# Will this change to a Trainium2 kernel pass its check?

The kernel runs 3 model parts in a row (gemma1b, dsv2, olmo1) on the 8 cores of one Trainium2 chip. It is written with Tile and Bass and kept as a source tree under src/, which a build step joins into one file. The check builds it, runs it in the instruction-level simulator with the race detector on, and compares the outputs with a reference. The source before the change passes.

## The change

~~~diff
--- a/src/dsv2/inputs.py
+++ b/src/dsv2/inputs.py
@@ -15,18 +15,20 @@
 def load_tiles(k, name, k0, k1, after=()):
     out = {"w_q": "d_wq_raw", "w_lift": "d_lift", "w_o": "d_wo"}[name]
     k.m.setdefault(("loaded", out), []).append(k.stream.load(k.sb[out][:, k0:k1, :], tiles(k.ins[f"dsv2_{name}"], k0, k1), after))
-def load_up(k, name, *starts, after=()):
+def load_up(k, name, *starts, after=(), ahead=None):
     for k0 in starts:
         out = k.sb[f"d_{name}"][:, FF * k0 : FF * (k0 + 4)].rearrange("p (c m n) -> p c m n", m=2, n=FF)
-        k.m.setdefault(f"d_{name}", []).append(k.stream.load(out, row_pairs(k.ins[f"dsv2_w_{name}"], k0 // 2, k0 // 2 + 2), after))
+        src, step = row_pairs(k.ins[f"dsv2_w_{name}"], k0 // 2, k0 // 2 + 2), 1 if ahead else 2
+        pairs = [(out[:, c : c + step], src[:, c : c + step]) for c in range(0, 2, step)]
+        k.m.setdefault(f"d_{name}", []).append(k.stream.pieces(pairs, after, ahead=ahead))
 def zero_down(k):
     for rows in (slice(32, 64), slice(64, 128)):
         k.pool.wait(k.pool.last)
         k.m["d_down zeros"] = k.pool.done(k.nc.gpsimd.memset(k.sb["d_down"][rows, 5, :], 0.0))
-def load_down(k, after):
+def load_down(k, after=()):
     for j in range(6):
         rows = 128 if j < 5 else HIDDEN[5][1]
         src = k.ins["dsv2_w_down"][128 * j : 128 * j + rows, :]
         ready = [after, k.m["folded"], k.m["d_down zeros"], k.m["d_prob", 1, 1] if j == 4 else None]
-        k.m.setdefault("d_down", []).append(k.stream.load(k.sb["d_down"][0:rows, j, :], src, ready, run=1024))
+        k.m.setdefault(("d_down", j // 3), []).append(k.stream.load(k.sb["d_down"][0:rows, j, :], src, ready, run=1024, ahead=3))
 
--- a/src/dsv2/mlp.py
+++ b/src/dsv2/mlp.py
@@ -38,9 +38,9 @@
 def down(k, g, n, bank, parts=(0, 1)):
     sb, (i, quad) = k.sb, divmod(n, 2)
     y = k.banks.acc(bank, 128, 512).rearrange("p (s c) -> p s c", s=4)
-    k.pe.wait(k.m["d_down"], k.banks.free[bank] if parts[0] == 0 else None)
+    k.pe.wait(k.banks.free[bank] if parts[0] == 0 else None)
     for part in parts:
-        k.pe.wait(k.m["d_hid", g, part])
+        k.pe.wait(k.m["d_down", part], k.m["d_hid", g, part])
         for j in range(3 * part, 3 * part + 3):
             w = sb["d_down"][:, j, :].rearrange("p (s i c) -> p i s c", s=8, i=2)[:, i, 4 * quad : 4 * quad + 4, :]
             t = mm(k, y, sb[f"d_hid{g}"][:, j, :], w, j == 0, j == 5, mark=j == 3 * part + 2)
--- a/src/dsv2/plan.py
+++ b/src/dsv2/plan.py
@@ -29,6 +29,6 @@
     row("D", 1024, ("d_a", [128, FF + PAD], BF))
     row("D", 3584, ("y1_tok", [128, 2, 256], BF), *((f"d_hid{g}", [128, 6, EACH], BF) for g in range(GROUPS)), ("x2b", [128, 2, 256], BF))
     row("D", 7680, ("y1f", [48, 256], BF))
-    for name, place_ in (("src0", 12800), ("src1", 17408), ("dst0", 8704), ("dst1", 32768)):
+    for name, place_ in (("src0", 27136), ("src1", 17408), ("dst0", 8704), ("dst1", 32768)):
         row("D", place_, (f"d_y_{name}", [128, 8, 2, EACH], BF))
 
--- a/src/olmo1/plan.py
+++ b/src/olmo1/plan.py
@@ -9,9 +9,9 @@
     row("D", 36864, ("o_v1", [128, 16, 128], BF))
     row("D", 21504, ("o_v2", [128, 16, 128], BF))
     row("D", 50368, ("o_wo", [128, 16, 256], BF))
-    at = row("D", 27168, ("o_e", [96, 128], F32), ("o_qk", [128, 4, 48], BF),
+    at = row("D", 13312, ("o_e", [96, 128], F32), ("o_qk", [128, 4, 48], BF),
              ("o_vT", [128, 96], F32), ("o_q", [128, 96], BF), ("o_qxk", [128, 96], F32))
-    assert at <= 31232
+    assert at <= 17408
     row("D", 8704, ("o_pb", [96, 1024], BF), ("o_pT", [128, 8, 96], BF))
     row("D", 25632, ("o_cg", [128, 16, 48], BF))
     row("D", 31232, ("o_s", [128, 96], F32))
--- a/src/phases/dsv2.py
+++ b/src/phases/dsv2.py
@@ -11,11 +11,10 @@
     if sent == "kvT":
         inputs.load_tiles(k, "w_o", 0, 16, k.m["kvT", 0].ready)
         inputs.load_up(k, "gate", 8, 12)
-    elif sent == "d_mix":
-        inputs.load_up(k, "up", 0, after=[k.m["d_mix", 0].read, k.m["w parts", 1].read])
+        inputs.load_up(k, "up", 0, 4, after=k.m["w parts", 1].read, ahead=2)
     else:
-        inputs.load_up(k, "up", 4, 8, 12, after=k.m["xg", 0].read)
-        inputs.load_down(k, k.m["d_mix", 1].read)
+        inputs.load_up(k, "up", 8, 12, after=k.m["xg", 0].read)
+        inputs.load_down(k)
 def projections(k, g, banks):
     project.rotary(k, g, banks[0])
     for part, bank in zip((2, 0), banks[1:]):
@@ -58,7 +57,6 @@
     project.query(k, 1, 1, banks[3])
     for h in (0, 1):
         attend.mix(k, 0, h, h)
-    stream_behind(k, "d_mix")
     take_projections(k, 1, banks, (7, 2))
     for g in (0, 1):
         finish.spread_rows(k, g)
@@ -86,10 +84,9 @@
         attend.turn_probs(k, 1, h, bank)
     for h, bank in ((0, 6), (1, 7)):
         attend.mix(k, 1, h, bank)
-    stream_behind(k, "mixes")
+    stream_behind(k, "xg")
     act_tables.use(k, "exp tanh")
     g_mlp.down_part(k, 2, 1, 1, True)
-    out.seed(k, 1, 4)
     g_mlp.down_part(k, 2, 2, 5, False)
     finish.turn_all_rows(k, 0, (6, 7))
     finish.turn_all_rows(k, 1, (6, 7))
--- a/src/phases/last.py
+++ b/src/phases/last.py
@@ -10,17 +10,14 @@
     mlp.up(k, 0, 0, 1)
     mlp.hidden(k, 0, 0)
     for n in range(3):
-        inputs.load_keys(k, n, k.m["up done", 2])
+        inputs.load_keys(k, n, k.m["up done", 2], 5)
+    project.prepare(k)
     mlp.up(k, 0, 1, 0)
     mlp.turn_hidden(k, 0, 0, True)
-    out.w_o(k, 1, 4)
-    out.take(k, 1, 4)
-    mlp.up(k, 0, 1, 1, 0, 4)
-    out.send(k, 1, 4, 5)
-    mlp.up(k, 0, 1, 1, 4)
+    mlp.up(k, 0, 1, 1)
     mlp.hidden(k, 0, 1)
-    stream_for_olmo1(k)
     banks = (6, 7, 4, 5)
+    out.seed(k, 1, 0)
     for n in (0, 1):
         mlp.down(k, 0, n, banks[n], (0,))
     mlp.turn_hidden(k, 0, 1, False)
@@ -29,60 +26,66 @@
     for n in range(4):
         mlp.down(k, 0, n, banks[n], (1,))
     mlp.send_first(k)
-    finish.start(k, 2, 6)
-    finish.late_scale(k, 7)
+    out.w_o(k, 1, 0)
+    stream_for_olmo1(k)
+    out.take(k, 1, 0)
+    turn_keys(k, (6,), 0, on_act=True)
+    out.send(k, 1, 0, 3)
 def stream_for_olmo1(k):
     for i in range(3):
-        inputs.load_projection(k, i, [k.m["rows", "y0_0"], k.m["rows", "y0_1"], k.m["down 1", 2], k.m["seeded", 1]])
+        inputs.load_projection(k, i, [k.m["rows", "y0_0"], k.m["rows", "y0_1"], k.m["down 1", 2], k.m["seeded", 1]], 5)
     for part in (0, 1):
-        inputs.load_values(k, part, [k.m["query", 1, 1], k.m["kn", 1, 1], k.m["d_v", 1]])
+        inputs.load_values(k, part, [k.m["query", 1, 1], k.m["kn", 1, 1], k.m["d_v", 1]], 5)
     for part in (2, 3):
-        inputs.load_values(k, part, k.m["d_out", 1])
+        inputs.load_values(k, part, k.m["d_out", 1], 5)
 def second_group(k):
-    project.prepare(k)
+    turn_keys(k, (7, 4, 5, 6), 1, 2, 3, 4)
+    finish.start(k, 2, 1)
+    turn_keys(k, (7, 4), 5, 6)
+    finish.late_scale(k, 2)
+    mlp.first_rows(k, 5, 6)
+    project.send(k)
+    turn_keys(k, (7, 4), 7, 8)
+    finish.late_end(k, 2)
+    turn_keys(k, (5, 6, 7), 9, 10, 11)
     out.scales(k, 1)
+    finish.turn_rows(k, 2, (4, 5))
+    for part in (4, 5):
+        inputs.load_values(k, part, [k.m["y0 read"], k.m["y", 2].read], 5)
     mlp.up(k, 1, 0, 0)
-    finish.late_end(k, 5)
-    finish.turn_rows(k, 2, (6, 7))
-    for part in (4, 5):
-        inputs.load_values(k, part, [k.m["y0 read"], k.m["y", 2].read])
     mlp.up(k, 1, 0, 1)
     mlp.hidden(k, 1, 0)
-    mlp.first_rows(k, 7, 6)
-    project.send(k)
+    mlp.rows(k, 0, 6)
+def olmo1(k):
+    project.center(k, 4)
     mlp.up(k, 1, 1, 0)
+    project.token_scales(k, 4)
     mlp.turn_hidden(k, 1, 0, True)
+    project.project(k, 5)
+    project.spread_scales(k, 4)
     mlp.up(k, 1, 1, 1)
     mlp.hidden(k, 1, 1)
     inputs.load_wo(k, [k.m["d_up", 1, 1, 1], k.m["d_mix", 1].read])
-    turn_keys(k, (4, 5), 0, 1)
-    mlp.turn_hidden(k, 1, 1, True)
-    turn_keys(k, (6, 7, 4, 5), 2, 3, 4, 5, 6, 7, 8)
-    mlp.rows(k, 0, 6)
-def olmo1(k):
-    project.center(k, 4)
-    turn_keys(k, (7, 5), 9, 10, on_act=True)
-    project.token_scales(k, 4)
-    mlp.down(k, 1, 0, 0)
-    project.project(k, 5)
-    project.spread_scales(k, 4)
-    mlp.down(k, 1, 1, 1)
     project.rotate(k, 4, 5)
-    turn_keys(k, (7,), 11)
-    mlp.down(k, 1, 2, 2)
+    mlp.down(k, 1, 0, 6, (0,))
+    mlp.down(k, 1, 1, 7, (0,))
     for name in ("y0_0", "y0_1", "y0_2"):
         k.finished.output(k.sp, name)
     attend.scores(k, 0, 96, 4)
-    attend.turn_scores(k, 4, 5, 6)
-    attend.softmax(k, 5, 6)
-    mlp.down(k, 1, 3, 3)
-    attend.turn_probs(k, (5, 7), 6)
+    mlp.turn_hidden(k, 1, 1, True)
+    attend.turn_scores(k, 4, 5, 2)
+    attend.softmax(k, 5, 2)
+    for n, bank in ((0, 6), (1, 7)):
+        mlp.down(k, 1, n, bank, (1,))
+    attend.turn_probs(k, (5, 3), 2)
+    mlp.down(k, 1, 2, 6)
     attend.mix(k, 0, 4)
     attend.mix(k, 1, 4)
-    mlp.rows(k, 1, 6, (0,))
-    warm(k, 3, 4)
+    mlp.down(k, 1, 3, 7)
+    mlp.rows(k, 1, 0, (0,))
+    warm(k, 3, 1)
     o_out.w_o(k, 4)
-    mlp.rows(k, 1, 7, (1,))
+    mlp.rows(k, 1, 0, (1,))
 def dsv2_mlp_and_olmo1(k):
     first_group(k)
     second_group(k)
~~~

## Review

In src/phases/last.py, what is the order of mlp, project, turn_keys and out calls before the change, and which banks does each one take?

~~~text
$ cat -n src/phases/last.py | sed -n '1,80p'
1	from src.common.warm import warm
2	from src.dsv2 import mlp, out
3	from src.gemma1b import finish
4	from src.olmo1 import attend, inputs, project
5	from src.olmo1 import out as o_out
6	from src.phases.keys import turn_keys
7	def first_group(k):
8	    out.scales(k, 0)
9	    mlp.up(k, 0, 0, 0)
10	    mlp.up(k, 0, 0, 1)
11	    mlp.hidden(k, 0, 0)
12	    for n in range(3):
13	        inputs.load_keys(k, n, k.m["up done", 2])
14	    mlp.up(k, 0, 1, 0)
15	    mlp.turn_hidden(k, 0, 0, True)
16	    out.w_o(k, 1, 4)
17	    out.take(k, 1, 4)
18	    mlp.up(k, 0, 1, 1, 0, 4)
19	    out.send(k, 1, 4, 5)
20	    mlp.up(k, 0, 1, 1, 4)
21	    mlp.hidden(k, 0, 1)
22	    stream_for_olmo1(k)
23	    banks = (6, 7, 4, 5)
24	    for n in (0, 1):
25	        mlp.down(k, 0, n, banks[n], (0,))
26	    mlp.turn_hidden(k, 0, 1, False)
27	    for n in (2, 3):
28	        mlp.down(k, 0, n, banks[n], (0,))
29	    for n in range(4):
30	        mlp.down(k, 0, n, banks[n], (1,))
31	    mlp.send_first(k)
32	    finish.start(k, 2, 6)
33	    finish.late_scale(k, 7)
34	def stream_for_olmo1(k):
35	    for i in range(3):
36	        inputs.load_projection(k, i, [k.m["rows", "y0_0"], k.m["rows", "y0_1"], k.m["down 1", 2], k.m["seeded", 1]])
37	    for part in (0, 1):
38	        inputs.load_values(k, part, [k.m["query", 1, 1], k.m["kn", 1, 1], k.m["d_v", 1]])
39	    for part in (2, 3):
40	        inputs.load_values(k, part, k.m["d_out", 1])
41	def second_group(k):
42	    project.prepare(k)
43	    out.scales(k, 1)
44	    mlp.up(k, 1, 0, 0)
45	    finish.late_end(k, 5)
46	    finish.turn_rows(k, 2, (6, 7))
47	    for part in (4, 5):
48	        inputs.load_values(k, part, [k.m["y0 read"], k.m["y", 2].read])
49	    mlp.up(k, 1, 0, 1)
50	    mlp.hidden(k, 1, 0)
51	    mlp.first_rows(k, 7, 6)
52	    project.send(k)
53	    mlp.up(k, 1, 1, 0)
54	    mlp.turn_hidden(k, 1, 0, True)
55	    mlp.up(k, 1, 1, 1)
56	    mlp.hidden(k, 1, 1)
57	    inputs.load_wo(k, [k.m["d_up", 1, 1, 1], k.m["d_mix", 1].read])
58	    turn_keys(k, (4, 5), 0, 1)
59	    mlp.turn_hidden(k, 1, 1, True)
60	    turn_keys(k, (6, 7, 4, 5), 2, 3, 4, 5, 6, 7, 8)
61	    mlp.rows(k, 0, 6)
62	def olmo1(k):
63	    project.center(k, 4)
64	    turn_keys(k, (7, 5), 9, 10, on_act=True)
65	    project.token_scales(k, 4)
66	    mlp.down(k, 1, 0, 0)
67	    project.project(k, 5)
68	    project.spread_scales(k, 4)
69	    mlp.down(k, 1, 1, 1)
70	    project.rotate(k, 4, 5)
71	    turn_keys(k, (7,), 11)
72	    mlp.down(k, 1, 2, 2)
73	    for name in ("y0_0", "y0_1", "y0_2"):
74	        k.finished.output(k.sp, name)
75	    attend.scores(k, 0, 96, 4)
76	    attend.turn_scores(k, 4, 5, 6)
77	    attend.softmax(k, 5, 6)
78	    mlp.down(k, 1, 3, 3)
79	    attend.turn_probs(k, (5, 7), 6)
80	    attend.mix(k, 0, 4)
~~~

The diff shows tiles d_y_src0 and o_e moved in region D. Which other tiles does src/dsv2/plan.py place in D, and at which offsets?

~~~text
$ cat -n src/dsv2/plan.py | sed -n '1,60p'
1	from src.common.kit import BF, F32
2	from src.dsv2.config import EACH, FF, GROUPS, PAD
3	def place(k):
4	    row = k.sb.row
5	    row("C", 0, ("pair_gains", [9, 256], BF))
6	    row("C", 0, ("d_wq", [128, 9, 384], BF), ("d_wkv", [128, 9, 192], BF), ("d_lift", [128, 4, 512], BF), ("d_wo", [128, 16, 256], BF),
7	        ("d_down", [128, 6, 2048], BF))
8	    at = row("C", 24704, ("d_wq_raw", [128, 16, 384], BF), ("d_wkv_raw", [128, 16, 192], BF))
9	    assert at <= k.sb.at["d_down"] + 5 * 4096
10	    row("A", 0, ("d_gate", [128, 16 * FF], BF), ("d_up", [128, 16 * FF], BF))
11	    at = row("D", 43712, *((f"yr{h}", [128, 8, 11, 16], BF) for h in (0, 1)),
12	             *((f"kvT{h}", [128, 512], BF) for h in (0, 1)), *((f"kv_src{h}", [128, 64], BF) for h in (0, 1)),
13	             *((f"k_raw{h}", [128, 128], BF) for h in (0, 1)))
14	    at = row("D", at, ("qn", [128, 2, 256], BF), ("q_raw", [128, 256], BF), ("q_rot", [128, 256], BF), ("d_t1", [128, 128], F32),
15	        ("d_t2", [128, 128], F32), ("d_cosT", [128, 256], BF), ("d_sinT", [128, 256], BF), ("d_mix_src", [128, 2, 128], BF),
16	        ("k_rot", [128, 256], BF), ("kn", [128, 2, 256], BF), ("fold", [128, 384], F32))
17	    assert k.sb.at["fold"] == 58304 and at <= 60096
18	    row("D", 56768, ("fold2", [128, 384], F32))
19	    row("D", 60096, ("x2", [128, 2, 256], F32))
20	    row("D", 0, ("lat_sq0", [128, 4, 128], BF), ("lat_r0", [128, 128], F32), ("d_prob0", [128, 2, 128], F32), ("d_probn0", [128, 2, 128], BF),
21	        ("d_probT0", [128, 2, 128], BF), ("d_v", [128, 2, 256], BF), ("d_mix0", [128, 8, 2, 128], BF))
22	    row("D", 8704, ("lat_sq1", [128, 4, 128], BF), ("lat_r1", [128, 128], F32), ("d_probn1", [128, 2, 256], BF), ("d_probT1", [128, 2, 256], BF))
23	    row("D", 13312, ("d_mix1", [128, 8, 2, 128], BF))
24	    row("D", 49344, ("xg1", [128, 8, 258], BF))
25	    row("C", 41088, ("d_prob1", [128, 2, 256], F32))
26	    row("D", 27136, ("xg0", [128, 8, 258], BF), ("xg_src", [128, 2, 258], BF))
27	    row("D", 2560, ("x2_sq", [128, 2, 256], BF))
28	    row("D", 42176, ("d_th", [128, 384], F32))
29	    row("D", 1024, ("d_a", [128, FF + PAD], BF))
30	    row("D", 3584, ("y1_tok", [128, 2, 256], BF), *((f"d_hid{g}", [128, 6, EACH], BF) for g in range(GROUPS)), ("x2b", [128, 2, 256], BF))
31	    row("D", 7680, ("y1f", [48, 256], BF))
32	    for name, place_ in (("src0", 12800), ("src1", 17408), ("dst0", 8704), ("dst1", 32768)):
33	        row("D", place_, (f"d_y_{name}", [128, 8, 2, EACH], BF))
~~~

The diff moves the row that starts with o_e from 27168 to 13312. Which tiles does src/olmo1/plan.py place in D around 13312 to 17408 and around 27136?

~~~text
$ cat -n src/olmo1/plan.py | sed -n '1,40p'
1	from src.common.kit import BF, F32
2	def place(k):
3	    row = k.sb.row
4	    row("B", 0, ("o_kT", [128, 96, 128], BF), ("o_w", [128, 3, 16, 256], BF))
5	    at = row("C", 0, ("o_v0", [128, 64, 128], BF), ("o_c", [128, 16, 48], BF), ("o_sq", [128, 16, 48], BF), ("o_mix", [128, 8, 2, 48], BF))
6	    assert at <= 22656
7	    row("A", 44160, ("y1T", [128, 8, 2, 48], BF))
8	    row("D", 46016, ("y1_first", [128, 2, 48], BF))
9	    row("D", 36864, ("o_v1", [128, 16, 128], BF))
10	    row("D", 21504, ("o_v2", [128, 16, 128], BF))
11	    row("D", 50368, ("o_wo", [128, 16, 256], BF))
12	    at = row("D", 27168, ("o_e", [96, 128], F32), ("o_qk", [128, 4, 48], BF),
13	             ("o_vT", [128, 96], F32), ("o_q", [128, 96], BF), ("o_qxk", [128, 96], F32))
14	    assert at <= 31232
15	    row("D", 8704, ("o_pb", [96, 1024], BF), ("o_pT", [128, 8, 96], BF))
16	    row("D", 25632, ("o_cg", [128, 16, 48], BF))
17	    row("D", 31232, ("o_s", [128, 96], F32))
~~~

The diff makes mlp.down wait on d_down per part. Which tiles and waits do up, hidden, turn_hidden, down and first_rows use in src/dsv2/mlp.py?

~~~text
$ cat -n src/dsv2/mlp.py | sed -n '1,80p'
1	import concourse.bass as bass
2	from src.common.kit import ACT, ALU
3	from src.common.ops import act_copy, activate, copy, mm, stt, tt, turn
4	from src.dsv2.config import FF, PAD, PARTS
5	BANKS = ((0, 2), (1, 3))
6	FIRST = 48
7	def pad_hidden(k):
8	    k.pool.wait(k.m["d_prob", 0, 0], k.m["d_prob", 0, 1])
9	    k.m["d_zeros"] = k.pool.done(k.nc.gpsimd.memset(k.sb["d_a"][:, FF : FF + PAD], 0.0))
10	def up(k, g, part, which, k0=0, k1=16):
11	    sb, w, bank, (h0, n) = k.sb, ("d_gate", "d_up")[which], BANKS[part][which], PARTS[part]
12	    k.pe.wait(k.m[w][0], k.m["xg", g], k.banks.free[bank] if k0 == 0 else None)
13	    for kt in range(k0, k1):
14	        k.pe.wait(k.m[w][kt // 4])
15	        t = mm(k, k.banks.acc(bank, 128, n), sb[f"xg{g}"][:, kt // 2, 128 * (kt % 2) : 128 * (kt % 2) + 128],
16	               sb[w][:, FF * kt + h0 : FF * kt + h0 + n], kt == 0, kt == 15, mark=kt == k1 - 1)
17	    k.m["d_up", g, part, which] = t
18	def hidden(k, g, part):
19	    sb, (gate, up_), (h0, n) = k.sb, BANKS[part], PARTS[part]
20	    a, th = sb["d_a"][:, h0 : h0 + n], sb["d_th"][:, 0:n]
21	    k.act.wait(k.m["d_up", g, part, 0], k.m["x2_half", g], k.m.get("d_th free"))
22	    t = activate(k, th, k.banks.acc(gate, 128, n), ACT.Tanh, scale=sb[f"x2_half{g}"][:])
23	    k.dve.wait(t, k.m["turned", 0, part] if g else None)
24	    s = k.banks.free[gate] = k.m["d_th free"] = stt(k.dve, a, th, 1.0, k.banks.acc(gate, 128, n), ALU.add, ALU.mult)
25	    k.dve.wait(s, k.m["d_up", g, part, 1], k.m["x2_square", g])
26	    k.m["d_hid rows", g, part] = k.banks.free[up_] = stt(k.dve, a, k.banks.acc(up_, 128, n), sb[f"x2_square{g}"][:], a, ALU.mult, ALU.mult)
27	def turn_hidden(k, g, part, on_act):
28	    sb, bank = k.sb, BANKS[part][0]
29	    k.pe.wait(k.m["d_hid rows", g, part], k.m["d_zeros"], k.banks.free[bank])
30	    for j in range(3):
31	        at = 128 * (3 * part + j)
32	        t = turn(k, k.banks.turn(bank, 128, 128, 128 * j), sb["d_a"][:, at : at + 128], k.c["ident"], mark=j == 2)
33	    k.m["turned", g, part] = t
34	    out, src = sb[f"d_hid{g}"][:, 3 * part : 3 * part + 3, :], k.banks.turn(bank, 128, 384).rearrange("p (j t) -> p j t", j=3)
35	    lane = k.act if on_act else k.dve
36	    lane.wait(t)
37	    k.m["d_hid", g, part] = k.banks.free[bank] = act_copy(k, out, src) if on_act else copy(k.dve, out, src)
38	def down(k, g, n, bank, parts=(0, 1)):
39	    sb, (i, quad) = k.sb, divmod(n, 2)
40	    y = k.banks.acc(bank, 128, 512).rearrange("p (s c) -> p s c", s=4)
41	    k.pe.wait(k.m["d_down"], k.banks.free[bank] if parts[0] == 0 else None)
42	    for part in parts:
43	        k.pe.wait(k.m["d_hid", g, part])
44	        for j in range(3 * part, 3 * part + 3):
45	            w = sb["d_down"][:, j, :].rearrange("p (s i c) -> p i s c", s=8, i=2)[:, i, 4 * quad : 4 * quad + 4, :]
46	            t = mm(k, y, sb[f"d_hid{g}"][:, j, :], w, j == 0, j == 5, mark=j == 3 * part + 2)
47	    if parts[-1] == 0:
48	        return
49	    src, dst = sb[f"d_y_src{g}"], sb[f"d_y_dst{g}"]
50	    lane, out = (k.dve, k.act)[n % 2], src[:, 4 * quad : 4 * quad + 4, i, :]
51	    lane.wait(t)
52	    e = k.banks.free[bank] = act_copy(k, out, y) if n % 2 else copy(k.dve, out, y)
53	    k.m["d_y part", g, n] = e
54	    if g and quad:
55	        after = [k.m["d_y part", g, n - 1], e, k.m["y1T"]]
56	        k.m["d_y", g, i] = [k.exchange.scatter(dst[:, :, i, :], src[:, :, i, :], "R p S c -> S p R c", after=after)]
57	def send_first(k):
58	    src, dst, word = k.sb["d_y_src0"], k.sb["d_y_dst0"], "R p S i c -> S p R i c"
59	    after = [*(k.m["d_y part", 0, n] for n in range(4)), k.m["d_mix", 1]]
60	    sends = [k.exchange.scatter(dst[rows], src[rows], word, after=after) for rows in (slice(0, FIRST), slice(FIRST, 128))]
61	    k.m["d_y first"], k.m["d_y", 0, 0], k.m["d_y", 0, 1] = sends[0], sends, sends
62	def _sums(k, g, bank, tokens, tiles):
63	    count = tiles[-1] + 1 - tiles[0]
64	    y = k.banks.acc(bank, tokens, 128 * count)
65	    for r in range(8):
66	        t = mm(k, y, k.c["ident"][0:tokens, 0:tokens], k.sb[f"d_y_dst{g}"][0:tokens, r, tiles[0] : tiles[-1] + 1, :], r == 0, r == 7, mark=r == 7)
67	    return y, t
68	def first_rows(k, bank, turn_bank):
69	    sb = k.sb
70	    k.pe.wait(k.m["d_y first"], k.banks.free[bank])
71	    y, t = _sums(k, 0, bank, FIRST, (0, 1))
72	    k.dve.wait(t, k.m["x2", 0])
73	    a = k.banks.free[bank] = tt(k.dve, sb["y1f"][:], y, sb["x2"][0:FIRST, 0, :], ALU.add)
74	    k.pe.wait(a, k.banks.free[turn_bank])
75	    for m in (0, 1):
76	        t = turn(k, k.banks.turn(turn_bank, 128, FIRST, FIRST * m), sb["y1f"][:, bass.ds(m, 128, step=2)], k.c["ident"][0:FIRST, 0:FIRST], mark=m == 1)
77	    k.dve.wait(t)
78	    k.m["y1 first"] = k.banks.free[turn_bank] = copy(k.dve, sb["y1_first"][:], k.banks.turn(turn_bank, 128, 2 * FIRST).rearrange("p (m t) -> p m t", m=2))
79	def rows(k, g, bank, tiles=(0, 1)):
80	    sb, cols = k.sb, slice(128 * tiles[0], 128 * tiles[-1] + 128)
~~~

The diff reorders center, prepare, send, token_scales and rotate. What does each of them read, write and wait on in src/olmo1/project.py?

~~~text
$ cat -n src/olmo1/project.py | sed -n '1,80p'
1	from src.common.kit import ALU, BF, F32, X
2	from src.common.norms import column_sums, over_tiles, over_tokens, pooled_end, pooled_start, squares
3	from src.common.ops import copy, mm, stt, ts, tt
4	def prepare(k):
5	    sb, dve = k.sb, k.dve
6	    temp = sb.tiny("o_rot_t", [128, 128], F32)
7	    dve.wait(k.m["tables"], k.m["gains"])
8	    a = ts(dve, temp[:], k.c["ident"], k.g["cos"], ALU.mult)
9	    dve.wait(a)
10	    k.m["o_rot"] = stt(dve, sb.tiny("o_rot", [128, 128], BF)[:], k.c["swap128"], k.g["sin"], temp[:], ALU.mult, ALU.add)
11	    mask = sb.tiny("o_mask", [96, 8], F32)
12	    by_slot = k.c["ident"][0:96, 0:96].rearrange("p (h m j) -> p j h m", h=2, j=4)
13	    k.m["o_mask"] = dve.done(k.nc.vector.tensor_reduce(out=mask[:].rearrange("p (j h) -> p j h", h=2), in_=by_slot, axis=X, op=ALU.add))
14	    k.pool.wait(k.pool.last)
15	    k.m["ones_f"] = k.pool.done(k.nc.gpsimd.memset(sb.tiny("ones_f", [128, 1], F32)[:], 1.0))
16	def send(k):
17	    k.m["y1T"] = k.exchange.gather(k.sb["y1T"][:].rearrange("p r m t -> p r (m t)"), k.sb["y1_first"][:].rearrange("p m t -> p (m t)"), "R p f -> S p R f",
18	                                     after=[k.m["y1 first"]])
19	def center(k, bank):
20	    sb, y = k.sb, k.sb["y1T"][:].rearrange("p r m t -> p (r m) t")
21	    mean, t = column_sums(k, bank, [y[:, j, :] for j in range(16)], sb["over2048"][:], [k.m["y1T"], k.m["over2048"]])
22	    k.dve.wait(k.m["y1T"], t)
23	    k.m["o_cg"], k.m["o_sq"] = [], []
24	    for i in (slice(0, 8), slice(8, 16)):
25	        c = k.banks.free[bank] = tt(k.dve, sb["o_c"][:, i, :], y[:, i, :], over_tiles(mean, 8), ALU.subtract)
26	        k.dve.wait(c)
27	        k.m["o_cg"].append(tt(k.dve, sb["o_cg"][:, i, :], sb["o_c"][:, i, :], over_tokens(k.g["o_a"][:, i], 48), ALU.mult))
28	        k.m["o_sq"].append(squares(k, sb["o_c"][:, i, :], c, sb["o_sq"][:, i, :]))
29	def project(k, bank):
30	    out = k.banks.acc(bank, 128, 288).rearrange("p (t b) -> p t b", t=6)
31	    k.pe.wait(k.banks.free[bank], k.m["eps"])
32	    mm(k, k.banks.acc(bank, 128, 288), k.sb["ones"][:], k.sb["zero"][:].to_broadcast([128, 288]), True, False)
33	    for piece in (0, 1):
34	        k.pe.wait(k.m["o_cg"][piece], [k.m["o_w", i][2 * piece : 2 * piece + 2] for i in range(3)])
35	        for part in range(6):
36	            for j in range(8 * piece, 8 * piece + 8):
37	                t = mm(k, out[:, part, :], k.sb["o_w"][:, part // 2, j, 128 * (part % 2) : 128 * (part % 2) + 128], k.sb["o_cg"][:, j, :],
38	                       False, part == 5 and j == 15, mark=j == 15)
39	    k.m["o_qkv"] = t
40	def token_scales(k, bank):
41	    k.m["o_total"] = pooled_start(k, k.sb["o_sq"][:], k.m["o_sq"], k.sb.tiny("o_total", [48, 1], F32)[:], 2048, bank)
42	def spread_scales(k, bank):
43	    scale, t = pooled_end(k, k.sb["o_total"][:], k.m["o_total"], bank)
44	    k.dve.wait(t)
45	    k.m["o_scale"] = k.banks.free[bank] = copy(k.dve, k.sb.tiny("o_scale", [128, 48], F32)[:], scale)
46	def rotate(k, bank, qkv_bank):
47	    sb, dve = k.sb, k.dve
48	    qkv = k.banks.acc(qkv_bank, 128, 288).rearrange("p (t b) -> p t b", t=6)
49	    dve.wait(k.m["o_qkv"], k.m["o_scale"])
50	    a = tt(dve, sb["o_qk"][:], qkv[:, 0:4, :], over_tiles(sb["o_scale"][:], 4), ALU.mult)
51	    k.m["o_vT"] = k.banks.free[qkv_bank] = tt(dve, sb["o_vT"][:].rearrange("p (h b) -> p h b", h=2), qkv[:, 4:6, :], over_tiles(sb["o_scale"][:], 2), ALU.mult)
52	    k.pe.wait(a, k.m["o_rot"], k.banks.free[bank])
53	    rot = k.banks.acc(bank, 128, 192)
54	    t = mm(k, rot, sb["o_rot"][:], sb["o_qk"][:].rearrange("p a b -> p (a b)"), True, True, mark=True)
55	    dve.wait(t)
56	    k.m["o_q"] = copy(dve, sb["o_q"][:], rot[:, 0:96])
57	    dve.wait(k.m["o_q"])
58	    k.m["o_qxk"] = k.banks.free[bank] = tt(dve, sb["o_qxk"][:], sb["o_q"][:], rot[:, 96:192], ALU.mult)
~~~

The prior lines showed o_cg at 25632 with 16 times 48 times 2 bytes, ending at 27168, while moved d_y_src0 starts at 27136: 32 bytes may be shared. Which gemma1b tiles lie in D and A?

~~~text
$ cat -n src/gemma1b/plan.py | sed -n '1,50p'
1	from src.common.kit import BF, F32
2	from src.gemma1b.config import EACH, FF, GROUPS, KT, OWN, PAD
3	BLOCK = 8704
4	def place(k):
5	    row = k.sb.row
6	    row("A", 0, ("x_tok", [128, 3, 1152], BF), ("xT", [128, 9, 384], BF), ("w_k", [128, 9, 256], BF), ("w_v", [128, 9, 256], BF),
7	        ("w_q", [128, 9, 256], BF), ("w_o", [128, 2, 1152], BF),
8	        *((f"w_{way}{a}", [128 - 64 * a, 1152], BF) for way in ("src", "dst") for a in (0, 1)))
9	    row("B", 0, ("w_gate", [128, KT * FF + PAD], BF), ("w_up", [128, KT * FF + PAD], BF), ("w_down", [128, 7, 1152], BF))
10	    row("B", 24576, *((f"y0_side{g}", [128, KT, 128], BF) for g in (0, 1)))
11	    row("D", 43712, ("y0_rows0", [128, 1152], BF))
12	    row("D", 58560, ("y0_rows1", [128, 768], BF))
13	    row("D", 59840, ("pairs", [128, 64], BF), ("pairs8", [64, 32], BF))
14	    k.sb.tiny("y0_rows2", [128, 384], BF)
15	    row("C", 22656, ("junk", [128, 3, 1152], BF), ("x48", [48, 1152], BF))
16	    at = row("D", 0, ("mask", [128, 2, 384], BF), ("cos", [128, 3, 128], BF), ("sin", [128, 3, 128], BF), ("head_gains", [1, 512], BF),
17	             ("ck", [128, 3, 256], F32), ("sk", [128, 3, 256], F32), ("cq", [128, 2, 256], F32), ("sq", [128, 2, 256], F32),
18	             ("kT", [128, 2, 384], BF), ("qT", [128, 2, 192], BF), ("v", [128, 3, 256], BF), ("t1", [128, 2, 256], F32),
19	             ("t2", [128, 2, 256], F32), ("kr", [128, 3, 256], BF), ("prob", [128, 2, 384], F32), ("probn", [128, 2, 384], BF),
20	             ("probT", [128, 3, 192], BF))
21	    at = row("D", at, ("mixT", [128, 2, 192], BF), ("cos_q", [128, 2, 128], BF), ("sin_q", [128, 2, 128], BF))
22	    assert at <= 32768
23	    at = row("D", 32768, ("xo", [128, KT, OWN], BF), ("x1", [128, KT, OWN], F32), ("nsq", [128, KT, OWN], BF), ("yg", [128, KT, OWN], F32))
24	    for g in range(GROUPS):
25	        at = row("D", at, (f"h_src{g}", [128, KT, EACH], BF), (f"yr_src{g}", [128, KT + 2, EACH], BF))
26	    at = row("D", at, ("y0_tok", [16, 1152], BF))
27	    assert at <= 43712
28	    for g in range(GROUPS):
29	        row("D", BLOCK * g + 4096, (f"y_src{g}", [128, 1152], BF), (f"y_dst{g}", [128, 1152], BF))
30	    row("D", BLOCK * 2, ("hT2", [128, 8, KT, EACH], BF), ("hid2", [128, 7, 128], BF), ("gate2", [128, 7, 128], BF))
31	    at = row("D", 43712, *((f"hT{g}", [128, 8, KT, EACH], BF) for g in (0, 1)), *((f"hid{g}", [128, 7, 128], BF) for g in (0, 1)),
32	             ("act1", [128, 2, 128], BF))
33	    assert at <= 58304
~~~

Where in src are the classes and marks defined?

~~~text
$ grep -rnE 'class |def (scatter|gather|wait|done|output|mark|_send|acc|turn|tiny)|EACH =|FF =|GROUPS|PARTS =|BLOCK =|OWN =|KT =|PAD =|HIDDEN =' src
src/olmo1/config.py:3:GROUPS, BY_DVE = 12, 5
src/olmo1/attend.py:3:from src.olmo1.config import BY_DVE, GROUPS, PAIRS, SCALE, slot
src/olmo1/attend.py:8:def turn_scores(k, s_bank, bank, new_bank):
src/olmo1/attend.py:46:def turn_probs(k, banks, new_bank):
src/olmo1/attend.py:65:    for g in range(8, GROUPS) if part else range(8):
src/olmo1/keys.py:2:def turn_part(k, n, bank, on_act):
src/gemma1b/config.py:1:TOKENS, D, HEAD, FF = 384, 1152, 256, 864
src/gemma1b/config.py:2:KT = 9
src/gemma1b/config.py:3:OWN = 48
src/gemma1b/config.py:7:HIDDEN = [(128 * j, min(128, FF - 128 * j)) for j in range(7)]
src/gemma1b/config.py:8:PAD = 128 * 7 - FF
src/gemma1b/config.py:9:PARTS = ((0, 512), (512, FF))
src/gemma1b/config.py:10:GROUPS, EACH = 3, 16
src/gemma1b/inputs.py:5:from src.gemma1b.config import FF, GROUPS, HIDDEN, KT, PAD, PARTS, WINDOW
src/gemma1b/inputs.py:35:    k.m["x48"] = [k.stream.load(x48[16 * g : 16 * g + 16, :], x[bass.ds(k.sp_pid * 16 + 128 * g, 16), :]) for g in range(GROUPS)]
src/gemma1b/turn_x.py:7:def turn_tile(k, kt):
src/gemma1b/turn_x.py:21:def turn_rest(k, n, bank):
src/gemma1b/plan.py:2:from src.gemma1b.config import EACH, FF, GROUPS, KT, OWN, PAD
src/gemma1b/plan.py:3:BLOCK = 8704
src/gemma1b/plan.py:24:    for g in range(GROUPS):
src/gemma1b/plan.py:28:    for g in range(GROUPS):
src/gemma1b/finish.py:52:def turn_all_rows(k, g, banks):
src/gemma1b/finish.py:58:def turn_rows(k, g, banks):
src/gemma1b/attend.py:16:def turn_probs(k, a, bank):
src/gemma1b/qkv.py:56:def turn_rotated(k, what, i, slot):
src/phases/attention.py:35:def turn_and_project_keys(k):
src/phases/keys.py:2:def turn_keys(k, banks, *parts, on_act=False):
src/common/finished.py:1:class Finished:
src/common/finished.py:6:    def output(self, lane, name):
src/common/finished.py:13:    def done(self):
src/common/kit.py:14:class Kit:
src/common/arena.py:5:class Arena:
src/common/arena.py:21:    def tiny(self, name, shape, dtype):
src/common/banks.py:2:class Banks:
src/common/banks.py:7:    def acc(self, b, n, cols, first=0):
src/common/banks.py:9:    def turn(self, b, n, cols, first=0):
src/common/stream.py:6:class Stream:
src/common/lanes.py:1:class Mark:
src/common/lanes.py:4:class Lane:
src/common/lanes.py:9:    def done(self, inst):
(61 lines in all)
~~~

Calls to finish.start, late_scale, late_end and turn_rows change place and bank. What does src/gemma1b/finish.py read, write and wait on in each?

~~~text
$ cat -n src/gemma1b/finish.py | sed -n '1,80p'
1	from src.common.kit import ALU, F32, I32
2	from src.common.norms import over_tiles, pooled_end, pooled_start, squares, token_scale
3	from src.common.ops import act_copy, copy, tt, turn
4	from src.gemma1b.config import D, EACH, KT
5	from src.gemma1b.mlp import total
6	from src.gemma1b.out import norm_end, norm_room, norm_start, own
7	def start(k, g, bank):
8	    y, ready = total(k, g, bank)
9	    k.banks.free[bank] = norm_start(k, g, y, ready, k.g["g_m2"])
10	def y0_of(k, g):
11	    return k.sb[f"yr_src{g}"][:, 0:9, :]
12	def end(k, g, bank):
13	    sb, y = k.sb, y0_of(k, g)
14	    a = norm_end(k, g, bank)
15	    k.dve.wait(a)
16	    sq, yg = norm_room(k, g)
17	    k.m["y0b", g] = tt(k.dve, y, yg, sb["x1"][:, :, own(g)], ALU.add)
18	    k.m["y0 sq", g] = squares(k, y, k.m["y0b", g], sq)
19	def late_scale(k, bank):
20	    k.m["late scale"] = pooled_start(k, norm_room(k, 2)[0], k.m["norm sq", 2], k.sb["n_total"][:], D, bank)
21	def late_end(k, bank):
22	    sb, yg = k.sb, norm_room(k, 2)[1]
23	    scale, t = pooled_end(k, sb["n_total"][:], k.m["late scale"], bank)
24	    k.dve.wait(k.m["norm gained", 2], t)
25	    a = k.banks.free[bank] = tt(k.dve, yg, yg, over_tiles(scale, KT), ALU.mult)
26	    k.dve.wait(a)
27	    k.m["y0b", 2] = tt(k.dve, y0_of(k, 2), yg, sb["x1"][:, :, own(2)], ALU.add)
28	def scale(k, g, bank):
29	    sb, src = k.sb, k.sb[f"yr_src{g}"]
30	    ones = [sb["twos"][:] if kt < 7 else sb["ones"][:] for kt in range(KT)]
31	    ready = [k.m["y0 sq", g], k.m["twos"]]
32	    scale = src.bitcast(F32)[:].rearrange("p a b -> p (a b)")[:, 72:88]
33	    k.m["y0 scale", g] = token_scale(k, norm_room(k, g)[0], ready, scale, 2048, bank, ones)
34	def send(k, g):
35	    sb, src = k.sb, k.sb[f"yr_src{g}"]
36	    k.m["yr", g] = k.exchange.gather(sb[f"yr{g}"].bitcast(I32)[:].rearrange("p r a b -> p r (a b)"), src.bitcast(I32)[:].rearrange("p a b -> p (a b)"),
37	                                      "R p f -> S p R f", after=[k.m["y0 scale", g], k.m["y0b", g]])
38	def _turn(k, n, src, outs, banks):
39	    done = []
40	    for b, k0, k1, out in ((banks[0], 0, 6, outs[0]), (banks[1], 6, 9, outs[1])):
41	        k.pe.wait(k.banks.free[b])
42	        for kt in range(k0, k1):
43	            t = turn(k, k.banks.turn(b, n, 128, 128 * (kt - k0)), src[:, kt, :], k.c["ident"], mark=kt == k1 - 1)
44	        k.act.wait(t)
45	        e = k.banks.free[b] = act_copy(k, out, k.banks.turn(b, n, 128 * (k1 - k0)))
46	        done.append(e)
47	    return done
48	def spread_rows(k, g):
49	    k.pool.wait(k.m["yr", g], k.m["up done", 2], k.pool.last)
50	    out = k.sb[f"y0_side{g}"][:].rearrange("p k (r t) -> p r k t", r=8)
51	    k.m["y0 side", g] = copy(k.pool, out, k.sb[f"yr{g}"][:, :, 0:9, :])
52	def turn_all_rows(k, g, banks):
53	    sb = k.sb
54	    k.pe.wait(k.m["y0 side", g])
55	    k.act.wait(k.m["y0 side", g], k.m["k_rot", 1], k.m["q_rot", 1])
56	    outs = (sb["y0_rows1"][:], sb["y0_rows2"][:]) if g else (sb["y0_rows0"][:, 0:768], sb["y0_rows0"][:, 768:1152])
57	    k.m["rows", f"y0_{g}"] = _turn(k, 128, sb[f"y0_side{g}"], outs, banks)
58	def turn_rows(k, g, banks):
59	    sb = k.sb
60	    k.pe.wait(k.m["y0b", g])
61	    done = _turn(k, EACH, y0_of(k, g), (sb["y0_tok"][:, 0:768], sb["y0_tok"][:, 768:1152]), banks)
62	    k.m["rows", "y0_2"] = k.exchange.gather(k.rows["y0_2"][:, :, :], sb["y0_tok"][:], after=done)
63	    k.m["y0 read"] = k.m["rows", "y0_2"].read
~~~

In finish.py late_end reads x1 and yg, and x1 at 33632 to 35360 lies inside d_y_dst1 at 32768 to 36864; late_end now follows project.send. finish.py calls norm_start, norm_end and norm_room from src/gemma1b/out.py. Which bytes does norm_room give for group 2, and which waits does norm_start make?

~~~text
$ cat -n src/gemma1b/out.py | sed -n '1,75p'
1	from src.common.kit import ALU, F32
2	from src.common.norms import over_tiles, over_tokens, pooled_end, pooled_start, squares, token_scale
3	from src.common.ops import act_copy, copy, mm, tt
4	from src.gemma1b.attend import ROWS
5	from src.gemma1b.config import D, EACH, KT, OWN
6	def partial(k, a, banks):
7	    sb, n, src = k.sb, ROWS[a], k.sb[f"w_src{a}"]
8	    k.pe.wait(k.m["mixT", a], k.m["w_o"])
9	    parts = []
10	    for c, bank in enumerate(banks):
11	        k.pe.wait(k.banks.free[bank])
12	        cols, y = slice(384 * c, 384 * c + 384), k.banks.acc(bank, n, 384)
13	        for half in (0, 1):
14	            t = mm(k, y, sb["mixT"][:, half, 128 * a : 128 * a + n], sb["w_o"][:, half, cols], half == 0, half == 1, mark=half == 1)
15	        lane = k.act if c == 1 else k.dve
16	        lane.wait(t)
17	        e = k.banks.free[bank] = act_copy(k, src[:, cols], y) if c == 1 else copy(k.dve, src[:, cols], y)
18	        parts.append(e)
19	    k.m["w parts", a] = k.exchange.scatter(sb[f"w_dst{a}"][:], src[:], "R (S q) c -> S (R q) c", after=parts)
20	def over_heads(k, a, bank):
21	    k.pe.wait(k.m["w parts", a], k.m["heads16"], k.m["heads8"], k.banks.free[bank])
22	    n = ROWS[a] // 8
23	    out = k.banks.acc(bank, 128, 2 * KT * n).rearrange("p (r k t) -> p k r t", r=2, k=KT)
24	    for m in range(KT):
25	        t = mm(k, out[:, m], k.sb[f"w_dst{a}"][:, 128 * m : 128 * m + 128], k.sb["heads8" if a else "heads16"][:], True, True, mark=m == KT - 1)
26	    k.m["y_attn", a] = t
27	def own(g):
28	    return slice(EACH * g, EACH * g + EACH)
29	def norm_room(k, g):
30	    return k.sb["nsq"][:, :, own(g)], k.sb["yg"][:, :, own(g)]
31	def norm_start(k, g, y, ready, gain):
32	    sq, yg = norm_room(k, g)
33	    a = k.m["norm sq", g] = squares(k, y, ready, sq)
34	    k.dve.wait(a, k.m["gains"])
35	    k.m["norm gained", g] = tt(k.dve, yg, y, over_tokens(gain, EACH), ALU.mult)
36	    return k.m["norm gained", g]
37	def norm_end(k, g, bank):
38	    (sq, yg), scale = norm_room(k, g), k.sb["n_scale"][:, own(g)]
39	    c = token_scale(k, sq, k.m["norm sq", g], scale, D, bank)
40	    k.dve.wait(k.m["norm gained", g], c)
41	    return tt(k.dve, yg, yg, over_tiles(scale, KT), ALU.mult)
42	def _natural(x, count):
43	    return x.rearrange("p k (g t r) -> p g k t r", g=count, r=2)
44	def _gain_first(k, a, y_bank):
45	    sb, first, count = k.sb, 2 * a, 2 - a
46	    cols = slice(EACH * first, EACH * (first + count))
47	    y = k.banks.acc(y_bank, 128, 2 * KT * 8 * count).rearrange("p (r k g t) -> p g k t r", r=2, k=KT, g=count)
48	    sq = [squares(k, y[:, i], k.m["y_attn", a], _natural(sb["nsq"][:, :, cols], count)[:, i]) for i in range(count)]
49	    gain = k.g["g_a2"].unsqueeze(2).unsqueeze(3).to_broadcast([128, KT, EACH // 2, 2])
50	    k.dve.wait(sq, k.m["gains"])
51	    for i in range(count):
52	        out = _natural(sb["yg"][:, :, cols], count)[:, i]
53	        k.m["norm gained", first + i] = k.banks.free[y_bank] = tt(k.dve, out, y[:, i], gain, ALU.mult)
54	    return sq, cols
55	def first_norm(k, y_bank, bank):
56	    sq, cols = _gain_first(k, 0, y_bank)
57	    scale = k.sb.tiny("n_scale", [128, OWN], F32)[:, cols]
58	    k.m["scale1"] = token_scale(k, k.sb["nsq"][:, :, cols], sq, scale, D, bank)
59	def second_start(k, g, scale=None, ready=None):
60	    sb, t, (_, yg) = k.sb, own(g), norm_room(k, g)
61	    k.dve.wait(k.m["norm gained", g], ready or k.m["scale1"])
62	    a = tt(k.dve, yg, yg, over_tiles(sb["n_scale"][:, t] if scale is None else scale, KT), ALU.mult)
63	    k.dve.wait(a, k.m["xo"])
64	    b = k.m["x1", g] = tt(k.dve, sb["x1"][:, :, t], yg, sb["xo"][:, :, t], ALU.add)
65	    k.dve.wait(b)
66	    k.m["x1 gained", g] = tt(k.dve, yg, sb["x1"][:, :, t], over_tokens(k.g["g_m"], EACH), ALU.mult)
67	    return a
68	def second_squares(k, g):
69	    k.m["x1 sq", g] = squares(k, k.sb["x1"][:, :, own(g)], k.m["x1", g], norm_room(k, g)[0])
70	def _h(k, g, scale, ready):
71	    k.dve.wait(k.m["x1 gained", g], ready)
72	    k.m["h", g] = tt(k.dve, k.sb[f"h_src{g}"][:], norm_room(k, g)[1], over_tiles(scale, KT), ALU.mult)
73	    return k.m["h", g]
74	def send(k, g, after=()):
75	    k.m["hT", g] = k.exchange.gather(k.sb[f"hT{g}"][:], k.sb[f"h_src{g}"][:], "R p k t -> S p R k t", after=[k.m["h", g], *after])
~~~

The class grep stopped before the exchange. Where are scatter and gather of the exchange defined?

~~~text
$ grep -rnE 'exchange *=|def scatter|def gather|class Exchange|barrier|\.ready|\.read\b' src
src/olmo1/attend.py:39:    k.act.wait(a, k.m["rows", "y1_0"].ready)
src/gemma1b/finish.py:63:    k.m["y0 read"] = k.m["rows", "y0_2"].read
src/phases/last.py:48:        inputs.load_values(k, part, [k.m["y0 read"], k.m["y", 2].read])
src/phases/last.py:57:    inputs.load_wo(k, [k.m["d_up", 1, 1, 1], k.m["d_mix", 1].read])
src/phases/mlp.py:47:                d_inputs.load_tiles(k, "w_q", k0, k1, k.m["y", 0].ready)
src/phases/attention.py:120:    inputs.load_up(k, "w_up", 0, 6, 9, k.m["w parts", 0].ready)
src/phases/dsv2.py:8:    inputs.load_up(k, "gate", 0, after=[k.m["y", 1].ready, k.m["x1", 2], k.m["y_attn", 1]])
src/phases/dsv2.py:9:    inputs.load_up(k, "gate", 4, after=k.m["yr", 0].read)
src/phases/dsv2.py:12:        inputs.load_tiles(k, "w_o", 0, 16, k.m["kvT", 0].ready)
src/phases/dsv2.py:15:        inputs.load_up(k, "up", 0, after=[k.m["d_mix", 0].read, k.m["w parts", 1].read])
src/phases/dsv2.py:17:        inputs.load_up(k, "up", 4, 8, 12, after=k.m["xg", 0].read)
src/phases/dsv2.py:18:        inputs.load_down(k, k.m["d_mix", 1].read)
src/common/kit.py:26:        self.exchange = Exchange(self)
src/common/exchange.py:4:class Exchange:
src/common/exchange.py:15:        mark.read = Mark(read, pool.eng.remote_dma_broadcast_local_sem_inc)
src/common/exchange.py:16:        mark.ready = after
src/common/exchange.py:17:        self.all_read.append(mark.read)
src/common/exchange.py:25:    def gather(self, out, in_, word=None, after=()):
src/common/exchange.py:27:    def scatter(self, out, in_, word, after=()):
src/dsv2/attend.py:32:    k.act.wait(t, k.m["d_mix", 0].read if g else None)
~~~

The grep pointed to src/common/exchange.py, and norm_room gives slices of nsq and yg for group 2. When may a remote write land, and which marks does a scatter or gather set?

~~~text
$ cat -n src/common/exchange.py | sed -n '1,28p'
1	from concourse import mybir
2	from src.common.lanes import Mark
3	F32 = mybir.dt.float32
4	class Exchange:
5	    def __init__(self, k):
6	        self.k, self.sends = k, 0
7	        self.all_read = []
8	    def _send(self, after, out, in_, **word):
9	        pool = self.k.pool
10	        pool.wait(after)
11	        n, self.sends = self.sends, self.sends + 1
12	        arrived, read = self.k.tc.alloc_semaphore(f"arrived{n}"), self.k.tc.alloc_semaphore(f"read{n}")
13	        trigger = pool.eng.remote_dma_broadcast_einops(out, in_, remote_sem=arrived, local_sem=read, **word)
14	        mark = Mark(arrived, trigger.ins.remote_sem_inc())
15	        mark.read = Mark(read, pool.eng.remote_dma_broadcast_local_sem_inc)
16	        mark.ready = after
17	        self.all_read.append(mark.read)
18	        return mark
19	    def prime(self):
20	        sb = self.k.sb
21	        if "prime_src" not in sb.tensors:
22	            self.k.m["prime_src"] = self.k.pool.done(self.k.nc.gpsimd.memset(sb.tiny("prime_src", [128, 2], F32)[:], 0.0))
23	        landing = sb.tiny(f"prime{self.sends}", [128, 8, 2], F32)
24	        self.all_read.append(self.gather(landing[:], sb["prime_src"][:], "R p c -> S p R c", after=[self.k.m["prime_src"]]))
25	    def gather(self, out, in_, word=None, after=()):
26	        return self._send(after, out, in_, repeat=word or "R p f -> S R p f")
27	    def scatter(self, out, in_, word, after=()):
28	        return self._send(after, out, in_, rearrange=word)
~~~

exchange.py waits on the after marks, which for a peer's d_y scatter of group 1 are its own d_y parts and y1T, while local late_end now follows project.send. The sizes above depend on constants of dsv2. What are EACH, FF, HIDDEN and GROUPS in src/dsv2/config.py?

~~~text
$ cat -n src/dsv2/config.py | sed -n '1,8p'
1	TOKENS, D, FF = 256, 2048, 684
2	YT = 9
3	SCALE = 0.093819419
4	EPS = 1e-6
5	HIDDEN = [(128 * j, min(128, FF - 128 * j)) for j in range(6)]
6	PAD = 128 * 6 - FF
7	PARTS = ((0, 384), (384, FF - 384))
8	GROUPS, EACH = 2, 128
~~~

EACH of dsv2 is 128, so d_y_src0 takes 4096 bytes. Does the check report an unordered access on d_y_dst1 or on d_y_src0?

## Verdict

1. The change reorders last.py, moves d_y_src0 to 27136 and o_e to 13312, and calls the d_up loads that start at 0 and 4 earlier, behind kvT.
2. o_cg ends at 27168, and d_y_src0 now starts at 27136. center writes o_cg with no wait on the read mark of send_first; y1T covers the send of rows 0 to 47, not that of rows 48 to 127.
3. Heaviest: d_y_dst1 (32768 to 36864) holds x1 (33632 to 35360) and part of yg. A peer's scatter of d_y 1 waits on y1T and its own parts (mlp.py 55). Before, late_end preceded first_rows on DVE, so y1T covered its reads. Now project.send precedes late_end, so y1T does not cover them. A peer's landing and late_end's accesses of x1 and yg are unordered: data race.

Forecast: data race.

## The check

~~~text
tile_stack_gemma1b_dsv2_olmo1.py: 46 modules, 1993 lines
E   concourse.bass_interp.WorkerRaceCondition: Worker process crashed during simulation: 1 (exit code 1), 3 (exit code 1), 4 (exit code 1), 5 (exit code 1), 6 (exit code 1), 7 (exit code 1), 8 (exit code 1)
E   Worker 1 raised bass_rust.RaceCondition: Single-core race (core 0)
E   WRITE(timed_kernel/o_cg_238) without proper synchronization with prior op READ(timed_kernel/d_y_src0_216) that updates read17 to 16, but this WRITE only waited on read17 >= 0. The prior op reads the source of core 0's remote-DMA group 17: 8 of 8 directions arrived; core 0 semaphore 170: arrival value 2, this WRITE is ordered after 16; core 4 semaphore 170: arrival value 6, this WRITE is ordered after 0; core 2 semaphore 170: arrival value 6, this WRITE is ordered after 0; core 6 semaphore 170: arrival value 6, this WRITE is ordered after 0; core 3 semaphore 170: arrival value 6, this WRITE is ordered after 0; core 5 semaphore 170: arrival value 8, this WRITE is ordered after 0; core 7 semaphore 170: arrival value 6, this WRITE is ordered after 0; core 1 semaphore 170: arrival value 6, this WRITE is ordered after 0 (semaphore values counted in increments since the start of the program).
E   Prior Instruction I-2505 :  PL RemoteDMABroadcastHostgenTriggerAnt out=[dt.bfloat16@timed_kernel/d_y_dst0_218_set+98304:[[2048, 80], [1, 2048]]] in=[dt.bfloat16@timed_kernel/d_y_src0_216_set+98304:[[2048, 80], [1, 2048]]] contiguous_bytes=512 remote_sem=170 remote_sem_name=arrived17 local_sem_update=SyncUpdate(sync_type='semaphore', id=171, ant_name='read17', update_mode='sem-add-imm', update_value=16, update_reg=None) src_stride_d=512 src_stride_i=262144 src_stride_j=0 dst_stride_s=512 dst_stride_i=262144 dst_stride_j=0 dim_i=80 dim_j=1 dst_shared=False cce=0 cce_dtype=0 replica_group_size=8 port_peer_only=False  layer=timed_kernel
E   Current Instruction I-2897 : DVE TensorTensor wait:S[lane_dve]>=234 out=[dt.bfloat16@timed_kernel/o_cg_238_set+384:[[768, 128], [1, 384]]] in=[dt.bfloat16@timed_kernel/o_c_223_set+384:[[768, 128], [1, 384]], dt.float32@timed_kernel/gains_by_pairs_722_set+10:[[18, 128], [1, 8], [0, 48]]] op=AluOpType.mult  update:S[lane_dve]++1 layer=timed_kernel
E   Prior READ AP: PhysicalAccessPattern(ap=[[2048, 80], [1, 256]], offset=98304, dtype=dt.bfloat16, dynamic_ap_info=None, memref='timed_kernel/d_y_src0_216', memsetref='timed_kernel/d_y_src0_216_set', shape_register=None, bass_ap=None)
E   Current WRITE AP: PhysicalAccessPattern(ap=[[768, 128], [1, 384]], offset=384, dtype=dt.bfloat16, dynamic_ap_info=None, memref='timed_kernel/o_cg_238', memsetref='timed_kernel/o_cg_238_set', shape_register=None, bass_ap=None)
E   Shadow view of prior READ:1554
E   Shadow view of current WRITE:1818
E   Prior Instruction Traceback:
E     File "test_sim_stack_gemma1b_dsv2_olmo1.py", line 1161, in test_tile_stack_gemma1b_dsv2_olmo1
E       _rtest()
E     File "test_sim_stack_gemma1b_dsv2_olmo1.py", line 867, in test_tile_stack_gemma1b_dsv2_olmo1
E       _ret = tile_stack_gemma1b_dsv2_olmo1_kernel(tc, ins, outs)
E     File "src/main.py:26, in tile_stack_gemma1b_dsv2_olmo1_kernel
E       schedule__run(k)
E     File "src/schedule.py:7, in schedule__run
E       phases_last__dsv2_mlp_and_olmo1(k)
E     File "src/phases/last.py:90, in phases_last__dsv2_mlp_and_olmo1
E       phases_last__first_group(k)
E     File "src/phases/last.py:28, in phases_last__first_group
E       dsv2_mlp__send_first(k)
E     File "src/dsv2/mlp.py:60, in dsv2_mlp__send_first
E       sends = [k.exchange.scatter(dst[rows], src[rows], word, after=after) for rows in (slice(0, dsv2_mlp__FIRST), slice(dsv2_mlp__FIRST, 128))]
E     File "src/common/exchange.py:28, in scatter
E       return self._send(after, out, in_, rearrange=word)
E     File "src/common/exchange.py:13, in _send
E       trigger = pool.eng.remote_dma_broadcast_einops(out, in_, remote_sem=arrived, local_sem=read, **word)
E     File "concourse/bass.py", line 830, in remote_dma_broadcast_einops
E   Current Instruction Traceback:
E     File "test_sim_stack_gemma1b_dsv2_olmo1.py", line 1161, in test_tile_stack_gemma1b_dsv2_olmo1
E       _rtest()
E     File "test_sim_stack_gemma1b_dsv2_olmo1.py", line 867, in test_tile_stack_gemma1b_dsv2_olmo1
E       _ret = tile_stack_gemma1b_dsv2_olmo1_kernel(tc, ins, outs)
E     File "src/main.py:26, in tile_stack_gemma1b_dsv2_olmo1_kernel
E       schedule__run(k)
E     File "src/schedule.py:7, in schedule__run
E       phases_last__dsv2_mlp_and_olmo1(k)
E     File "src/phases/last.py:92, in phases_last__dsv2_mlp_and_olmo1
...
E     File "src/common/ops.py:14, in common_ops__tt
E       return lane.done(lane.eng.tensor_tensor(out=out, in0=a, in1=b, op=op))
E   caused by RuntimeError: in instruction I-2897: OpDebugInfo(OpDebugInfoData { op_name: None, tensorizer_id: None, filename: Some("tile_stack_gemma1b_dsv2_olmo1.py"), lineno: Some(316), bass_funcname: Some("common_ops__tt"), kernel_name: Some("test_tile_stack_gemma1b_dsv2_olmo1:timed_kernel"), 
E   (The other workers' errors are in this exception's `raised`, and on stderr.)
1 failed
~~~

## Finding the cause

The run answered that the race is a write of o_cg against the send's read of d_y_src0 at rows 48 to 127. No d_y_dst1 race stood in the printed part. Which races, with which tiles, does check.log hold?

~~~text
$ grep -rnE 'without proper|potentially conflicting' check.log
537:E   WRITE(timed_kernel/o_cg_238) without proper synchronization with prior op READ(timed_kernel/d_y_src0_216) that updates read17 to 16, but this WRITE only waited on read17 >= 0. The prior op reads the source of core 0's remote-DMA group 17: 8 of 8 directions arrived; core 0 semaphore 170: arrival value 2, this WR
~~~

The o_v2 row ends at 21504 plus 4096, which is 25600, 32 bytes short of o_cg at 25632. Which code names o_cg and o_v2, and so could be touched by moving o_cg down 32 bytes?

~~~text
$ grep -rnE 'o_cg|o_v2|assert|align' src
src/olmo1/project.py:23:    k.m["o_cg"], k.m["o_sq"] = [], []
src/olmo1/project.py:27:        k.m["o_cg"].append(tt(k.dve, sb["o_cg"][:, i, :], sb["o_c"][:, i, :], over_tokens(k.g["o_a"][:, i], 48), ALU.mult))
src/olmo1/project.py:34:        k.pe.wait(k.m["o_cg"][piece], [k.m["o_w", i][2 * piece : 2 * piece + 2] for i in range(3)])
src/olmo1/project.py:37:                t = mm(k, out[:, part, :], k.sb["o_w"][:, part // 2, j, 128 * (part % 2) : 128 * (part % 2) + 128], k.sb["o_cg"][:, j, :],
src/olmo1/plan.py:6:    assert at <= 22656
src/olmo1/plan.py:10:    row("D", 21504, ("o_v2", [128, 16, 128], BF))
src/olmo1/plan.py:14:    assert at <= 17408
src/olmo1/plan.py:16:    row("D", 25632, ("o_cg", [128, 16, 48], BF))
src/gemma1b/plan.py:22:    assert at <= 32768
src/gemma1b/plan.py:27:    assert at <= 43712
src/gemma1b/plan.py:33:    assert at <= 58304
src/common/arena.py:17:        assert at % 32 == 0 and at + size <= room, (name, zone, at, size, room)
src/dsv2/plan.py:9:    assert at <= k.sb.at["d_down"] + 5 * 4096
src/dsv2/plan.py:17:    assert k.sb.at["fold"] == 58304 and at <= 60096
src/build.py:87:            assert isinstance(n.ctx, ast.Load) and n.lineno == n.end_lineno, f"{at}: not supported"
~~~

The one race line printed from check.log names o_cg against d_y_src0; the check output shows the error of worker 1. arena.py line 17 asks for offsets in steps of 32, and o_v2 ends at 25600, 32 bytes short of o_cg. Does the check still report an access after o_cg starts at 25600, such as the one of late_end on x1?

The message names center's write of o_cg (project.py 27) against the remote send that reads rows 48 to 127 of d_y_src0 (mlp.py 60), read17 at 0. o_cg starts at 25632 and holds 16 x 48 x 2 = 1536 bytes, so it ends at 27168. The diff line in dsv2/plan.py that puts src0 at 27136 makes the first 32 bytes of d_y_src0 the last 32 of o_cg. center waits on y1T, which rests on the first send (rows 0 to 47), not on the read mark of the second. At the former 12800, d_y_src0 did not share bytes with o_cg. o_v2 ends at 21504 + 4096 = 25600, so o_cg fits exactly in 25600 to 27136.

~~~diff
--- a/src/olmo1/plan.py
+++ b/src/olmo1/plan.py
@@ -13,6 +13,6 @@
              ("o_vT", [128, 96], F32), ("o_q", [128, 96], BF), ("o_qxk", [128, 96], F32))
     assert at <= 17408
     row("D", 8704, ("o_pb", [96, 1024], BF), ("o_pT", [128, 8, 96], BF))
-    row("D", 25632, ("o_cg", [128, 16, 48], BF))
+    row("D", 25600, ("o_cg", [128, 16, 48], BF))
     row("D", 31232, ("o_s", [128, 96], F32))
 
~~~

The race of o_cg with d_y_src0 should go away, since the two rows no longer share a byte. A further race is likely: the peers' scatter of d_y 1 into d_y_dst1 against late_end's accesses of x1 and yg, because project.send still precedes late_end.

~~~text
tile_stack_gemma1b_dsv2_olmo1.py: 46 modules, 1993 lines
E   concourse.bass_interp.WorkerRaceCondition: Worker process crashed during simulation: 1 (exit code 1), 2 (exit code 1), 3 (exit code 1), 4 (exit code 1), 5 (exit code 1), 6 (exit code 1), 7 (exit code 1)
E   Worker 1 raised bass_rust.RaceCondition: Multi-core race on timed_kernel/d_y_dst1_219: prior op issued by core 0, current op issued by core 2 (detected on core 0)
E   WRITE(timed_kernel/d_y_dst1_219) without proper synchronization with prior op READ(timed_kernel/x1_137) which is core 0 DVE instruction #223, but this WRITE is only synchronized with core 0 DVE instructions through #220.
E   Prior Instruction I-2742 : DVE TensorTensor wait:S[lane_dve]>=222 out=[dt.bfloat16@timed_kernel/yr_src2_145_set:[[176, 128], [1, 144]]] in=[dt.float32@timed_kernel/yg_139_set+32:[[432, 128], [48, 9], [1, 16]], dt.float32@timed_kernel/x1_137_set+32:[[432, 128], [48, 9], [1, 16]]] op=AluOpType.add  update:S[lane_dve]++1 layer=timed_kernel
E   Current Instruction I-3252 :  PL RemoteDMABroadcastHostgenTriggerAnt wait:S[arrived19]>=16 out=[dt.bfloat16@timed_kernel/d_y_dst1_219_set:[[2048, 128], [256, 8], [1, 128]]] in=[dt.bfloat16@timed_kernel/d_y_src1_217_set:[[2048, 128], [256, 8], [1, 128]]] contiguous_bytes=256 remote_sem=183 remote_sem_name=arrived22 local_sem_update=SyncUpdate(sync_type='semaphore', id=184, ant_name='read22', update_mode='sem-add-imm', update_value=16, update_reg=None) src_stride_d=512 src_stride_i=262144 src_stride_j=0 dst_stride_s=512 dst_stride_i=262144 dst_stride_j=0 dim_i=128 dim_j=1 dst_shared=False cce=0 cce_dtype=0 replica_group_size=8 port_peer_only=False  layer=timed_kernel
E   Prior READ AP: PhysicalAccessPattern(ap=[[432, 128], [48, 9], [1, 16]], offset=32, dtype=dt.float32, dynamic_ap_info=None, memref='timed_kernel/x1_137', memsetref='timed_kernel/x1_137_set', shape_register=None, bass_ap=None)
E   Current WRITE AP: PhysicalAccessPattern(ap=[[2048, 128], [1, 128]], offset=512, dtype=dt.bfloat16, dynamic_ap_info=None, memref='timed_kernel/d_y_dst1_219', memsetref='timed_kernel/d_y_dst1_219_set', shape_register=None, bass_ap=None)
E   Shadow view of prior READ:825
E   Shadow view of current WRITE:1803
E   Prior Instruction Traceback:
E     File "test_sim_stack_gemma1b_dsv2_olmo1.py", line 1161, in test_tile_stack_gemma1b_dsv2_olmo1
E       _rtest()
E     File "test_sim_stack_gemma1b_dsv2_olmo1.py", line 867, in test_tile_stack_gemma1b_dsv2_olmo1
E       _ret = tile_stack_gemma1b_dsv2_olmo1_kernel(tc, ins, outs)
E     File "src/main.py:26, in tile_stack_gemma1b_dsv2_olmo1_kernel
E       schedule__run(k)
E     File "src/schedule.py:7, in schedule__run
E       phases_last__dsv2_mlp_and_olmo1(k)
E     File "src/phases/last.py:91, in phases_last__dsv2_mlp_and_olmo1
E       phases_last__second_group(k)
E     File "src/phases/last.py:49, in phases_last__second_group
E       gemma1b_finish__late_end(k, 2)
E     File "src/gemma1b/finish.py:27, in gemma1b_finish__late_end
E       k.m["y0b", 2] = common_ops__tt(k.dve, gemma1b_finish__y0_of(k, 2), yg, sb["x1"][:, :, gemma1b_out__own(2)], common_kit__ALU.add)
E     File "src/common/ops.py:14, in common_ops__tt
E       return lane.done(lane.eng.tensor_tensor(out=out, in0=a, in1=b, op=op))
E   Current Instruction Traceback:
E     File "test_sim_stack_gemma1b_dsv2_olmo1.py", line 1161, in test_tile_stack_gemma1b_dsv2_olmo1
E       _rtest()
E     File "test_sim_stack_gemma1b_dsv2_olmo1.py", line 867, in test_tile_stack_gemma1b_dsv2_olmo1
E       _ret = tile_stack_gemma1b_dsv2_olmo1_kernel(tc, ins, outs)
E     File "src/main.py:26, in tile_stack_gemma1b_dsv2_olmo1_kernel
E       schedule__run(k)
E     File "src/schedule.py:7, in schedule__run
E       phases_last__dsv2_mlp_and_olmo1(k)
E     File "src/phases/last.py:92, in phases_last__dsv2_mlp_and_olmo1
E       phases_last__olmo1(k)
E     File "src/phases/last.py:79, in phases_last__olmo1
E       dsv2_mlp__down(k, 1, n, bank, (1,))
E     File "src/dsv2/mlp.py:56, in dsv2_mlp__down
...
E       trigger = pool.eng.remote_dma_broadcast_einops(out, in_, remote_sem=arrived, local_sem=read, **word)
E     File "concourse/bass.py", line 830, in remote_dma_broadcast_einops
E   (The other workers' errors are in this exception's `raised`, and on stderr.)
1 failed
~~~

The run answered that the o_cg message is gone and that the read of x1 by late_end is now named against the peer's scatter into d_y_dst1. DVE runs its list in order, so a place before first_rows would put late_end under the y1 first mark. Does the check pass with late_end there?

The message names core 2's scatter into d_y_dst1 (mlp.py 56) against core 0's DVE instruction 223, the read of x1 in late_end (finish.py 27); the write is ordered only after instruction 220. d_y_dst1 spans 32768 to 36864, x1 33632 to 35360. The scatter waits on y1T, whose gather on core 0 waits on y1 first, the last DVE write of first_rows. The diff places first_rows and project.send ahead of late_end(k, 2) in second_group, so the y1 first count does not include late_end. Before the change late_end stood ahead of first_rows on DVE, and y1T covered it. Ahead of first_rows, its bank 2 stays clear of banks 5 and 6.

~~~diff
--- a/src/phases/last.py
+++ b/src/phases/last.py
@@ -43,10 +43,10 @@
     finish.start(k, 2, 1)
     turn_keys(k, (7, 4), 5, 6)
     finish.late_scale(k, 2)
+    finish.late_end(k, 2)
     mlp.first_rows(k, 5, 6)
     project.send(k)
     turn_keys(k, (7, 4), 7, 8)
-    finish.late_end(k, 2)
     turn_keys(k, (5, 6, 7), 9, 10, 11)
     out.scales(k, 1)
     finish.turn_rows(k, 2, (4, 5))
~~~

The race of d_y_dst1 with x1 should go away, because the y1 first mark then counts late_end's reads and writes, those of yg included. The check likely passes; the remaining doubt is the early d_up load over w_src0, which no message has named.

~~~text
tile_stack_gemma1b_dsv2_olmo1.py: 46 modules, 1993 lines
Relative error of output 0 in the simulator: 5.175e-03
Relative error of output 1 in the simulator: 6.796e-03
Relative error of output 2 in the simulator: 7.742e-03
1 passed
~~~

The fix was run again with one part left out at a time (lines of the changed kernel):
- src/olmo1/plan.py:16: needed; without it: E   concourse.bass_interp.WorkerRaceCondition: Worker process crashed during simulation: 1 (exit code 1), 2 (exit code 1), 3 (exit code 1), 4 (exit code 1), 5 (exit code 1), 6 (exit code 1), 7 (exit c
- src/phases/last.py:46: needed; without it: E   KeyError: ('y0b', 2)
- src/phases/last.py:49: needed; without it: E   concourse.bass_interp.WorkerRaceCondition: Worker process crashed during simulation: 1 (exit code 1), 2 (exit code 1), 3 (exit code 1), 5 (exit code 1), 7 (exit code 1), 8 (exit code 1)

## Why

The change fails by two data races. It puts d_y_src0 at 27136 (src/dsv2/plan.py), while o_cg (src/olmo1/plan.py) ended at 27168; the first run names a write of o_cg against the send reading rows 48 to 127 of d_y_src0. With o_cg at 25600 the next run named a peer's scatter into d_y_dst1, which overlaps x1, against late_end's read of x1: in src/phases/last.py late_end had moved behind first_rows, whose mark the y1T gather waits on. With late_end ahead of first_rows the check passed. Leaving out the o_cg move, or keeping the old late_end call besides the new one, gave a WorkerRaceCondition. In the source before the change and in the version that passed, d_y_src0 shared no byte with o_cg and late_end preceded first_rows on DVE; the changed kernel had neither and raced.

Read before the verdict: src/phases/last.py:1-80, src/dsv2/plan.py:1-60, src/olmo1/plan.py:1-40, src/dsv2/mlp.py:1-80, src/olmo1/project.py:1-80, src/gemma1b/plan.py:1-50, src/gemma1b/finish.py:1-80, src/gemma1b/out.py:1-75, src/common/exchange.py:1-28, src/dsv2/config.py:1-8.
